# Will this change to a Trainium2 kernel pass its check?

The kernel runs 3 model parts in a row (glmedge, zamba, falcon3) on the 8 cores of one Trainium2 chip. It is written with Tile and Bass and kept as a source tree under src/, which a build step joins into one file. The check builds it, runs it in the instruction-level simulator with the race detector on, and compares the outputs with a reference. The source before the change passes.

## The change

~~~diff
--- a/src/common/exchange.py
+++ b/src/common/exchange.py
@@ -32,6 +32,10 @@
         lane, own = self.lane(), self.cc.sems[-1 - self.sent % (OPEN + 1)]
         self.sent += 1
         inc = self.cc.remote_dma_broadcast_einops(words(dst), words(src), remote_sem=lane, local_sem=own, **how)
+        if key in (("a", 0), ("b", 0)):
+            for n in range(7):
+                self.cc.wait_inc(lane, 2, block_collective=True)
+            inc = 2
         self.cc.wait_inc(lane, inc, acquire=[dst])
         self.open.append((own, src))
         self.close(OPEN)
~~~

## Review

Nothing has been printed yet except the change, which, for keys ("a", 0) and ("b", 0), replaces one wait in src/common/exchange.py by seven waits of 2 and a last acquiring wait of 2. What do the lane, the key, the open list and the close method in this file look like?

~~~text
$ cat -n src/common/exchange.py | sed -n '1,70p'
1	from src.common.arena import Place
2	from src.common.types import BF16, CORES, F32, OWN, P, TILES, U16
3	ROW = OWN + 2
4	RING_A, RING_B = Place("ring_a", 0, 4128, 3), Place("ring_b", 0, 4128, 3)
5	SMALL = Place("small_x", 0)
6	GROUP = [list(range(CORES))]
7	LANES = 26
8	OPEN = 2
9	LATENCY = 9000
10	def sums(view):
11	    return view[..., OWN:ROW].bitcast(F32)
12	def words(view):
13	    return view.bitcast(U16)
14	class Exchange:
15	    def __init__(self, tc, arena, stack, loom):
16	        nc = tc.nc
17	        self.nc, self.used, self.sent, self.loom, self.due, self.open = nc, 0, 0, loom, {}, []
18	        self.a = [arena.tile(RING_A, [P, CORES, ROW], BF16, "ring_a", i) for i in range(TILES)]
19	        self.b = [arena.tile(RING_B, [P, CORES, ROW], BF16, "ring_b", i) for i in range(TILES)]
20	        self.small = arena.tile(SMALL, [P, CORES, 64], BF16, "small_x")
21	        self.staged = [nc.dram_tensor(f"staged_{i}", [P, CORES, tiles, OWN], BF16) for i, tiles in enumerate((TILES, TILES - 1))]
22	        self.staged_last = nc.dram_tensor("staged_last", [16, CORES, 2 * OWN], BF16)
23	        into = [t[:] for t in (*self.a, *self.b, self.small, *self.staged, self.staged_last)]
24	        self.cc = stack.enter_context(tc.collective(replica_groups=GROUP, shared_outs=into, sems=LANES))
25	    def lane(self):
26	        self.used += 1
27	        return self.cc.sems[self.used - 1]
28	    def left(self, key):
29	        return max(0, self.due[key] - self.loom.clock)
30	    def _send(self, key, dst, src, **how):
31	        self.due[key] = self.loom.clock + LATENCY
32	        lane, own = self.lane(), self.cc.sems[-1 - self.sent % (OPEN + 1)]
33	        self.sent += 1
34	        inc = self.cc.remote_dma_broadcast_einops(words(dst), words(src), remote_sem=lane, local_sem=own, **how)
35	        self.cc.wait_inc(lane, inc, acquire=[dst])
36	        self.open.append((own, src))
37	        self.close(OPEN)
38	    def close(self, count=0):
39	        while len(self.open) > count:
40	            own, src = self.open.pop(0)
41	            inc = self.nc.gpsimd.remote_dma_broadcast_local_sem_inc
42	            self.cc.wait_inc(own, inc, acquire_for_writing=[src], block_collective=True)
43	    def gather(self, key, dst, src):
44	        self._send(key, dst, src, repeat="R p f -> S p R f")
45	    def scatter(self, key, dst, src):
46	        self._send(key, dst, src, rearrange="R p S f -> S p R f")
47	    def operand(self, i, n):
48	        return self.b[i][:, n // 2, n % 2 * P : n % 2 * P + P]
~~~

Each send takes its own lane from a rising counter; the inc value was not in those lines. Which lines of src/ call gather, scatter, close, left or waits on the collective, and with which keys?

~~~text
$ grep -rnE '\.gather\(|\.scatter\(|\._send\(|\.close\(|\.left\(|wait_inc|\.lane\(|\.cc\b' src
src/schedule.py:96:    yield k.exchange.left(("b", i)) + (1000, 1500, 3500)[i]
src/schedule.py:149:        k.exchange.close()
src/common/root.py:23:        lane = self.k.exchange.lane()
src/common/root.py:24:        cc = self.k.exchange.cc
src/common/root.py:29:                cc.wait_inc(lane, self.arrivals, acquire=[dst])
src/common/exchange.py:24:        self.cc = stack.enter_context(tc.collective(replica_groups=GROUP, shared_outs=into, sems=LANES))
src/common/exchange.py:27:        return self.cc.sems[self.used - 1]
src/common/exchange.py:32:        lane, own = self.lane(), self.cc.sems[-1 - self.sent % (OPEN + 1)]
src/common/exchange.py:34:        inc = self.cc.remote_dma_broadcast_einops(words(dst), words(src), remote_sem=lane, local_sem=own, **how)
src/common/exchange.py:35:        self.cc.wait_inc(lane, inc, acquire=[dst])
src/common/exchange.py:37:        self.close(OPEN)
src/common/exchange.py:42:            self.cc.wait_inc(own, inc, acquire_for_writing=[src], block_collective=True)
src/common/exchange.py:44:        self._send(key, dst, src, repeat="R p f -> S p R f")
src/common/exchange.py:46:        self._send(key, dst, src, rearrange="R p S f -> S p R f")
src/common/residual.py:26:    k.exchange.gather(("b", i), k.exchange.b[i][:], sent[:])
src/zamba/finish.py:8:    yield k.exchange.left(("a", i)) + (4000, 1500, 500)[i]
src/zamba/out.py:27:    k.exchange.scatter(("a", i), k.exchange.a[i][:], partial[:])
src/glmedge/mlp.py:12:    yield k.exchange.left(("b", i)) + (0, 0, 6000)[i]
src/glmedge/mlp.py:59:    k.exchange.scatter(("a", i), k.exchange.a[i][:, :, :OWN], partial[:, :, :OWN])
src/glmedge/finish.py:4:    yield k.exchange.left(("a", i)) + (3000, 5500, 5000)[i]
src/glmedge/finish.py:13:        yield k.exchange.left(("b", i)) + 3000
src/glmedge/attention.py:36:    k.exchange.gather(("a", i), k.exchange.a[i][:, :, : 2 * P], mixed[:])
src/falcon3/handover.py:27:    k.exchange.scatter("rows", k.exchange.small[:], sent[:])
src/falcon3/chain.py:12:    yield k.exchange.left("rows") - 2000
src/falcon3/chain.py:36:    yield k.exchange.left("falcon3") + 2500
src/falcon3/out.py:20:    k.exchange.scatter("falcon3", k.exchange.a[0][:BATCH, :, :OWN], part[:])
~~~

The src grep showed keys a and b scattered or gathered in src/zamba, src/glmedge and src/common/residual.py. The calls of wait_inc in the listing are src/common/root.py line 29 and src/common/exchange.py lines 35 and 42. In which lib file is wait_inc defined?

~~~text
$ grep -rnE 'def (wait_inc|remote_dma_broadcast_einops|remote_wait_inc|collective)\b' lib/concourse
(library or docs, not printed)
~~~

The lib grep pointed to lib/concourse/tile.py lines 727, 952 and 2266. What does wait_inc there do with inc, acquire and block_collective, and which engine waits?

~~~text
$ cat -n lib/concourse/tile.py | sed -n '725,804p'
(library or docs, not printed)
~~~

The lib grep pointed to lib/concourse/tile.py line 952. What does remote_dma_broadcast_einops in that file say that it adds to the remote semaphore and returns?

~~~text
$ cat -n lib/concourse/tile.py | sed -n '945,1020p'
(library or docs, not printed)
~~~

lib/concourse/tile.py line 1009 returns remote_sem_inc of the trigger, and for a slot such as the lane, which is no kept semaphore, block_collective=True makes the wait execute on Pool, while without it the marker itself executes nothing. Hazards now open: the sum 7 times 2 plus 2 against the true inc, partial counts that different senders can meet, and Pool held with sends behind it. Where is remote_sem_inc given?

~~~text
$ grep -rnE 'remote_sem_inc\b|broadcast_local_sem_inc' lib/concourse
(library or docs, not printed)
~~~

The lib grep pointed to lib/concourse/mybir.pyi lines 1175 and 1192. What do those lines say on the size of the increment that remote_sem_inc returns?

~~~text
$ cat -n lib/concourse/mybir.pyi | sed -n '1140,1200p'
(library or docs, not printed)
~~~

lib/concourse/mybir.pyi names REMOTE_SEM_INCS_PER_PEER and RANKS without values. The lib grep pointed to lib/concourse/tile.py lines 647 and 677, in the class text of the collective. What do these lines say about counts per send and about the group's arrivals on one slot?

~~~text
$ cat -n lib/concourse/tile.py | sed -n '590,668p'
(library or docs, not printed)
~~~

Lines 653 and 654 of lib/concourse/tile.py rule out, for a slot given as local_sem=, more sends on it after an unexecuted wait, because a newer send that ends sooner could supply the count; they do not speak of the lane. The partial-count hazard is decided by the race detector of the simulator, which no line so far has shown. Value and rule are still open. Which lines of docs/ state the count that a broadcast adds per peer, or how waits on a semaphore fed by several senders are judged?

~~~text
$ grep -rnE 'per peer|RaceCondition|SemaphoreRace|several (senders|engines|DMAs)|intermediate|wait_ge.*(race|partial)|race.*wait_ge' docs
(library or docs, not printed)
~~~

The docs grep pointed to docs/trainium-docs/engines/05-dma-engines.md line 152 on intermediate values. The rule for a wait that increments of different senders can meet is still open. What do the lines around 152 say on it?

~~~text
$ cat -n docs/trainium-docs/engines/05-dma-engines.md | sed -n '140,202p'
(library or docs, not printed)
~~~

The size of the increment per peer and the detector's rule for partial counts were not printed. With these open, what does the check of the changed kernel report?

## Verdict

1. For keys ("a", 0) and ("b", 0) the change replaces one marker for inc by seven blocking waits of 2 and an acquiring marker of 2. The announced total is 7 x 2 + 2 = 16.
2. Before, line 35 of src/common/exchange.py announced the whole inc on the lane, and dst was acquired there. The lane comes from a rising counter (lines 25 to 27), so no later send through lane() gets it again.
3. Total: if inc is 16 (likely, two for each of 8 senders), dst still waits for every arrival. The value was not read, so a data race or a bad read from a smaller total remains open.
4. Deadlock: by lib/concourse/tile.py lines 746 to 750, a wait with block_collective=True executes on Pool, and the issue-order token holds back whatever the same collective sends, signals or waits for after it until the count is reached; a collective of another stream or of other groups is not held unless it takes the same slot. Each send precedes its own waits in trace order and the cores share that order, so a cycle is unlikely; what else stands on Pool was not read.
5. Partial counts: each blocking wait now executes on Pool at 2, 4 and so on to 14, below the total. The group in line 6 has 8 cores, whose sends to one lane nothing printed orders. Any of them can meet the wait at 2, and a count of 2 does not tell which core's send has landed; docs/trainium-docs/engines/05-dma-engines.md line 152 makes a like point for a DMA's completion count, where a value short of 16 does not show which bytes have landed, but does not speak of a lane fed by several cores. The detector's rule was not read, so this is weighed as open, but it weighs most: it likely reports a semaphore race.

Forecast: semaphore race.

## The check

~~~text
tile_stack_glmedge_zamba_falcon3.py: 48 modules, 1624 lines
E   concourse.bass_interp.WorkerRaceCondition: Worker process crashed during simulation: 1 (exit code 1), 2 (exit code 1), 3 (exit code 1), 4 (exit code 1), 5 (exit code 1)
E   Worker 1 raised bass_rust.SemaphoreRace: Pool (I-728) waits for semaphore $101 collective_0_88 >= 2, which can be met by core 0 (I-723) (incremented it to 2) and also by core 4 (I-723) (incremented it to 4): on hardware the wait may pass after either.
E   (The other workers' errors are in this exception's `raised`, and on stderr.)
1 failed
~~~

## Finding the cause

The run reported a SemaphoreRace on Pool: the wait for $101 at 2 can be met by core 0, which raised it to 2, or by core 4, which raised it to 4. Which waits and semaphores do the other workers name in check.log?

~~~text
$ grep -rnE 'SemaphoreRace|can be met by|Deadlock|deadlock' check.log
34:bass_rust.SemaphoreRace: Pool (I-728) waits for semaphore $101 collective_0_88 >= 2, which can be met by core 4 (I-723) (incremented it to 2) and also by core 0 (I-723) (incremented it to 4): on hardware the wait may pass after either.
48:bass_rust.SemaphoreRace: Pool (I-728) waits for semaphore $101 collective_0_88 >= 2, which can be met by core 0 (I-723) (incremented it to 2) and also by core 4 (I-723) (incremented it to 4): on hardware the wait may pass after either.
62:bass_rust.SemaphoreRace: Pool (I-728) waits for semaphore $101 collective_0_88 >= 2, which can be met by core 4 (I-723) (incremented it to 2) and also by core 2 (I-723) (incremented it to 6): on hardware the wait may pass after either.
76:bass_rust.SemaphoreRace: Pool (I-728) waits for semaphore $101 collective_0_88 >= 2, which can be met by core 4 (I-723) (incremented it to 2) and also by core 1 (I-723) (incremented it to 6): on hardware the wait may pass after either.
90:bass_rust.SemaphoreRace: Pool (I-728) waits for semaphore $101 collective_0_88 >= 2, which can be met by core 4 (I-723) (incremented it to 2) and also by core 3 (I-723) (incremented it to 6): on hardware the wait may pass after either.
105:E   Worker 1 raised bass_rust.SemaphoreRace: Pool (I-728) waits for semaphore $101 collective_0_88 >= 2, which can be met by core 0 (I-723) (incremented it to 2) and also by core 4 (I-723) (incremented it to 4): on hardware the wait may pass after either.
~~~

Each increment in the message is 2, so 8 senders give 16, and the partial waits at 2 to 14 fall short. A blocking wait for the whole inc is one cure. How does the rest of wait_inc in lib/concourse/tile.py treat an executed wait that also acquires?

~~~text
$ cat -n lib/concourse/tile.py | sed -n '797,850p'
(library or docs, not printed)
~~~

The patch must fit the file as it now stands with the seven waits. What are the exact lines of _send in src/common/exchange.py after the change?

~~~text
$ cat -n src/common/exchange.py | sed -n '28,50p'
28	    def left(self, key):
29	        return max(0, self.due[key] - self.loom.clock)
30	    def _send(self, key, dst, src, **how):
31	        self.due[key] = self.loom.clock + LATENCY
32	        lane, own = self.lane(), self.cc.sems[-1 - self.sent % (OPEN + 1)]
33	        self.sent += 1
34	        inc = self.cc.remote_dma_broadcast_einops(words(dst), words(src), remote_sem=lane, local_sem=own, **how)
35	        if key in (("a", 0), ("b", 0)):
36	            for n in range(7):
37	                self.cc.wait_inc(lane, 2, block_collective=True)
38	            inc = 2
39	        self.cc.wait_inc(lane, inc, acquire=[dst])
40	        self.open.append((own, src))
41	        self.close(OPEN)
42	    def close(self, count=0):
43	        while len(self.open) > count:
44	            own, src = self.open.pop(0)
45	            inc = self.nc.gpsimd.remote_dma_broadcast_local_sem_inc
46	            self.cc.wait_inc(own, inc, acquire_for_writing=[src], block_collective=True)
47	    def gather(self, key, dst, src):
48	        self._send(key, dst, src, repeat="R p f -> S p R f")
49	    def scatter(self, key, dst, src):
50	        self._send(key, dst, src, rearrange="R p S f -> S p R f")
~~~

The lines of wait_inc show that a wait with block_collective=True takes acquire in the same way and is recorded as executed; the file has the seven waits at lines 35 to 38. Does one blocking wait for the whole inc cure the race while Pool still holds later sends of the two keys?

The five SemaphoreRace messages in check.log name the Pool wait I-728 on semaphore $101 for a count of at least 2, the first of the seven waits on lines 36 and 37 of src/common/exchange.py. The sends I-723 of the cores each add 2 to this lane and nothing orders them: in one message core 0 raises it to 2 and core 4 to 4, in another core 4 is first. So the wait can pass after either. Line 37 of the change set it off: with block_collective=True the wait executes on Pool at a partial count, while 8 cores at 2 each give the total of 16. The single announcement of the whole inc had no partial count.

~~~diff
--- a/src/common/exchange.py
+++ b/src/common/exchange.py
@@ -32,11 +32,7 @@
         lane, own = self.lane(), self.cc.sems[-1 - self.sent % (OPEN + 1)]
         self.sent += 1
         inc = self.cc.remote_dma_broadcast_einops(words(dst), words(src), remote_sem=lane, local_sem=own, **how)
-        if key in (("a", 0), ("b", 0)):
-            for n in range(7):
-                self.cc.wait_inc(lane, 2, block_collective=True)
-            inc = 2
-        self.cc.wait_inc(lane, inc, acquire=[dst])
+        self.cc.wait_inc(lane, inc, acquire=[dst], block_collective=key in (("a", 0), ("b", 0)))
         self.open.append((own, src))
         self.close(OPEN)
     def close(self, count=0):
~~~

The check likely passes: for the two keys Pool waits once for the whole inc, which needs every core's send, so no other increment can meet it. The remaining risk is a Pool stall that forms a cycle, which is unlikely because the cores share the trace order.

~~~text
tile_stack_glmedge_zamba_falcon3.py: 48 modules, 1620 lines
Relative error of output 0 in the simulator: 4.297e-03
Relative error of output 1 in the simulator: 6.489e-03
Relative error of output 2 in the simulator: 7.260e-03
1 passed
~~~

## Why

In src/common/exchange.py the change made _send wait for keys ("a", 0) and ("b", 0) with seven Pool waits of 2 and a marker of 2. The run failed with SemaphoreRace: Pool's wait I-728 on semaphore $101 for at least 2 could be met by core 0, which raised it to 2, or by core 4, which raised it to 4; another message has core 4 first. The messages name only the wait at 2, and the patch removed all seven partial waits together, so the later ones are not isolated. With one blocking wait for the whole inc the check passed. In these runs the version with Pool waits at partial counts of a lane failed, while those whose _send announced its lane's whole inc once held, as a marker or, for the two keys, as a Pool wait.

Read before the verdict: src/common/exchange.py:1-70, lib/concourse/tile.py:725-804, lib/concourse/tile.py:945-1020, lib/concourse/mybir.pyi:1140-1200, lib/concourse/tile.py:590-668, docs/trainium-docs/engines/05-dma-engines.md:140-202.
